# Will this change to a Trainium2 kernel pass its check?

The kernel runs 3 model parts in a row (glmedge, zamba, falcon3) on the 8 cores of one Trainium2 chip. It is written with Tile and Bass and kept as a source tree under src/, which a build step joins into one file. The check builds it, runs it in the instruction-level simulator with the race detector on, and compares the outputs with a reference. The source before the change passes.

## The change

~~~diff
--- a/src/common/exchange.py
+++ b/src/common/exchange.py
@@ -18,10 +18,11 @@
     def columns(self, b):
         mixg, mixs = self.k.t(f"mixg{b}")[:], self.k.t(f"mixs{b}")[:]
         self.gather(mixg.rearrange("p r h t -> p r (h t)"), mixs.rearrange("p h t -> p (h t)"))
-    def store(self, *pairs):
+    def store(self, order, *pairs):
         for arm in self.k.tc.SwitchCoreId([mybir.EngineType.SP]):
             for out, landed in pairs if arm.logical % CORES == 0 else ():
-                self.k.sp.dma_start(out=out.rearrange("p (r f) -> p r f", r=CORES), in_=landed)
+                out = out.rearrange(f"p (r f) -> {order}", r=CORES)
+                self.k.sp.dma_start(out=out, in_=landed.rearrange(f"p r f -> {order}"))
     def rows(self, layer, b):
         return self.k.outs[layer][b * 128 : (b + 1) * 128, :]
     def to_root(self, *pairs):
--- a/src/order2.py
+++ b/src/order2.py
@@ -102,7 +102,7 @@
         do(scan.links, 2, 2)
         do(gate.out, 1, 2, 3)
     x.scatter(t("recv1")[:], t("part1")[:])
-    x.store(*((x.rows(0, b), k.y[0][b]) for b in range(3)), (x.rows(1, 0), k.y[1][0]))
+    x.store("r p f", *((x.rows(0, b), k.y[0][b]) for b in range(3)), (x.rows(1, 0), k.y[1][0]))
     with section(k, "scores3") as do:
         do(qkv3.columns)
         do(keys.keys, 2)
@@ -127,6 +127,7 @@
         do(gate.leave, 2)
         do(out3.product)
     x.to_root((t("y3g")[:], t("y3s")[:]), (t("land")[:], t("res32")[:]), (k.y[1][1], t("res31")[:]))
-    x.store((k.outs[2][:, :], t("y3g")[:]), (x.rows(1, 2), t("land")[:]), (x.rows(1, 1), k.y[1][1]))
+    x.store("p r f", (k.outs[2][:, :], t("y3g")[:]), (x.rows(1, 2), t("land")[:]))
+    x.store("r p f", (x.rows(1, 1), k.y[1][1]))
     x.settle()
 
~~~

## Review

The change gives store an order string and uses it to rearrange both sides of each output DMA. How are store, to_root and settle written in src/common/exchange.py, and what memory and semaphores do they name?

~~~text
$ cat -n src/common/exchange.py | sed -n '1,70p'
1	from concourse import mybir
2	from concourse.libnrt import CoreAddress, get_dma_mask_from_physical, logical_to_physical_core_id
3	from src.common.types import CORES, GROUP, RAW
4	class Exchange:
5	    def __init__(self, k, buffers, rounds):
6	        self.k, self.turn, self.sent = k, 0, []
7	        self.cc = k.stack.enter_context(k.tc.collective(replica_groups=GROUP, shared_outs=buffers, sems=rounds))
8	    def send(self, out, src, **pattern):
9	        out, src = out.bitcast(RAW), src.bitcast(RAW)
10	        sem = self.cc.sems[self.turn]
11	        self.turn += 1
12	        inc = self.cc.remote_dma_broadcast_einops(out, src, remote_sem=sem, **pattern)
13	        self.cc.wait_inc(sem, inc, acquire=[out])
14	    def gather(self, out, mine):
15	        self.send(out, mine, repeat="R p f -> S p R f")
16	    def scatter(self, out, parts):
17	        self.send(out, parts, rearrange="R p S f -> S p R f")
18	    def columns(self, b):
19	        mixg, mixs = self.k.t(f"mixg{b}")[:], self.k.t(f"mixs{b}")[:]
20	        self.gather(mixg.rearrange("p r h t -> p r (h t)"), mixs.rearrange("p h t -> p (h t)"))
21	    def store(self, *pairs):
22	        for arm in self.k.tc.SwitchCoreId([mybir.EngineType.SP]):
23	            for out, landed in pairs if arm.logical % CORES == 0 else ():
24	                self.k.sp.dma_start(out=out.rearrange("p (r f) -> p r f", r=CORES), in_=landed)
25	    def rows(self, layer, b):
26	        return self.k.outs[layer][b * 128 : (b + 1) * 128, :]
27	    def to_root(self, *pairs):
28	        self.direct(pairs, lambda rank: [0], lambda rank: rank, range(CORES), lambda rank: rank == 0)
29	    def to_pair(self, out, mine):
30	        both = lambda rank: [rank - rank % 2, rank - rank % 2 + 1]
31	        self.direct([(out, mine)], both, lambda rank: rank % 2, None, lambda rank: True)
32	    def direct(self, pairs, targets, slot, senders, receives):
33	        sems = self.cc.sems[self.turn : self.turn + 2 * len(pairs)]
34	        self.turn += len(sems)
35	        self.sent += [(local, targets) for local in sems[1::2]]
36	        for arm in self.k.tc.SwitchCoreId([mybir.EngineType.Pool]):
37	            rank, core, mask = chip(arm)
38	            for (out, mine), sem, local in zip(pairs, sems[0::2], sems[1::2]):
39	                out, mine = out.bitcast(RAW), mine.bitcast(RAW)
40	                for to in targets(rank):
41	                    at, route = CoreAddress.from_physical(core(to)), mask(rank, to)
42	                    self.cc.remote_dma(out[:, slot(rank)], mine, remote_sem=sem, pid=at.pnc, routing_id=at.rid, dma_engine_mask=route, local_sem=local)
43	                if receives(rank):
44	                    total = sum(mask(src, rank).bit_count() for src in senders or targets(rank))
45	                    self.cc.wait_inc(sem, total, acquire=[out])
46	    def settle(self):
47	        for arm in self.k.tc.SwitchCoreId([mybir.EngineType.Pool]):
48	            rank, _, mask = chip(arm)
49	            for local, targets in self.sent:
50	                self.cc.wait_inc(local, sum(mask(rank, to).bit_count() for to in targets(rank)), block_collective=True)
51	def chip(arm):
52	    rank = arm.logical % CORES
53	    core = lambda r: logical_to_physical_core_id(arm.logical - rank + r, arm.node_id_4)
54	    return rank, core, lambda src, dst: get_dma_mask_from_physical(core(src), core(dst))
~~~

Lines 21 to 24 show store issuing DMAs on k.sp under arm.logical % CORES == 0, with landed unrearranged before the change. In the new order "r p f" the landed view no longer leads with the axis p. Store hands k.y buffers, y3g and land to the DMA, and their allocation is not shown yet. Where in src/ are y3g, land, outs, res31 and res32 declared or used?

~~~text
$ grep -rnE 'y3g|y3s|land\b|"land|\.outs|res3|\.y\[|\by=|\.y =' src
src/order2.py:55:    x.to_root(*((k.y[0][b], t(f"res2{b}")[:]) for b in range(3)))
src/order2.py:91:    x.to_root((k.y[1][0], t("res30")[:]))
src/order2.py:105:    x.store(*((x.rows(0, b), k.y[0][b]) for b in range(3)), (x.rows(1, 0), k.y[1][0]))
src/order2.py:106:    with section(k, "scores3") as do:
src/order2.py:129:    x.to_root((t("y3g")[:], t("y3s")[:]), (t("land")[:], t("res32")[:]), (k.y[1][1], t("res31")[:]))
src/order2.py:130:    x.store((k.outs[2][:, :], t("y3g")[:]), (x.rows(1, 2), t("land")[:]), (x.rows(1, 1), k.y[1][1]))
src/schedule.py:23:    k.y = [[k.nc.dram_tensor(f"y{layer}_{b}", [128, 8, 256], BF)[:] for b in BLOCKS] for layer in range(2)]
src/schedule.py:35:    buffers = [t(f"{name}{b}")[:] for name in ("mixg", "x1g", "recv") for b in BLOCKS] + [t(n)[:] for n in ("h3g", "q3g", "m3g", "y3g", "land")]
src/schedule.py:36:    k.exchange = Exchange(k, buffers + k.y[0] + k.y[1], 33)
src/common/ctx.py:7:        self.tc, self.nc, self.ins, self.outs, self.stack = tc, nc, ins, outs, stack
src/common/exchange.py:26:        return self.k.outs[layer][b * 128 : (b + 1) * 128, :]
src/zamba/gate.py:38:    ready = k.dve.tick(k.dve.scalar_tensor_tensor(t(f"res3{b}")[:], total, r, t(f"res2{b}")[:], ALU.mult, ALU.add))
src/zamba/gate.py:40:    k.now.post(f"res3{b}", ready)
src/zamba/plan.py:39:        a.place(f"res3{b}", m.A7 + 1536 + b * 512, [P, 256])
src/falcon3/hand.py:5:    t, x, pay, bank = k.t, k.t("res30")[:], k.t("pay3"), k.tr.hold(k.pe)
src/falcon3/hand.py:8:    k.pe.wait(*k.now.get("res30"))
src/falcon3/plan.py:16:    a.place("y3g", m.G_3 + 10496, [c.SEQ, 8, 256])
src/falcon3/plan.py:17:    a.place("land", m.A4, [P, 8, 256])
src/falcon3/plan.py:28:    a.place("y3s", o + 11872, [c.SEQ, 256])
src/falcon3/out.py:16:    full = k.pe.tick(k.pe.matmul(y, lhsT=t("pick")[:], rhs=t("res30")[:], start=False, stop=True))
src/falcon3/out.py:18:    ready = k.dve.tick(k.dve.tensor_copy(t("y3s")[:], y))
src/falcon3/out.py:20:    k.last("y3s", ready)
~~~

src/schedule.py line 23 makes each k.y a dram_tensor of [128, 8, 256], while src/falcon3/plan.py lines 16 and 17 place y3g and land with a.place; of these, only k.y gets "r p f". The new order puts r ahead of p on a landed view, so pages on partition placement in a DMA matter. Which docs lines speak of the partition axis, of DMA views or of descriptors?

~~~text
$ grep -rnE 'partition (dim|axis)|rearrange|descriptor|first (dim|axis)' docs
(library or docs, not printed)
~~~

The diff splits the last store in two, so the last copy gets its own SP switch. Where does lib/concourse define SwitchCoreId?

~~~text
$ grep -rnE 'SwitchCoreId|class .*Switch|_switch\b' lib/concourse
(library or docs, not printed)
~~~

The size and ring limits stay open for 8 by 128 pieces of 256 elements. Which lines of docs name ring capacity, descriptor limits, contiguity or element sizes for a DMA?

~~~text
$ grep -rnE '[Rr]ing (size|capacity|depth|is full)|512 ?B|non.contiguous|DRAM.?(->|to|→).?DRAM|max_dma_last_dim|16 (DMA )?(queues|engines|rings)|HWDGE.*(limit|max)|at most .* descriptors' docs
(library or docs, not printed)
~~~

The switch definition is at lib/concourse/tile.py 2623. Where does lib/concourse/tile.py define wait_inc?

~~~text
$ grep -rnE 'manual_schedule|def wait_inc|manual section|in_manual' lib/concourse/tile.py
(library or docs, not printed)
~~~

The docs grep pointed to docs/trainium-docs/engines/05-dma-engines.md lines 149 to 165 and 521, on how many engines a DMA uses. What do these lines give for the rule that picks the engines and for the per-engine limits?

~~~text
$ cat -n docs/trainium-docs/engines/05-dma-engines.md | sed -n '125,200p'
(library or docs, not printed)
~~~

The page on DMA engines says that the engine count is the largest k up to 16 that divides the sizes of both access patterns' slowest dimensions longer than 1 (as Bass emits them, and capped by sem_increment; some direct SWDGE copies on trn2 are an exception), and that on HWDGE the issuing sequencer posts the other 16 - k, so "r p f" gives at most eight engines if r stays outermost. The grep in lib/ pointed to lib/concourse/tile.py line 2623 for SwitchCoreId. What does its docstring state about several switches in a row on one engine, and about waits that reach across them?

~~~text
$ cat -n lib/concourse/tile.py | sed -n '2623,2700p'
(library or docs, not printed)
~~~

The SwitchCoreId docstring says that after the join each lane of a semaphore stands at the highest count that any arm reached, and the extra store adds one join. The grep in lib/concourse/tile.py pointed to line 727 for wait_inc, which direct calls with acquire=[out]. What does its docstring say about acquire and about accesses in a later switch?

~~~text
$ cat -n lib/concourse/tile.py | sed -n '727,805p'
(library or docs, not printed)
~~~

The wait_inc docstring states that accesses which this core makes later to a buffer named in acquire are held until the arrivals are in, and that, if the arms announced differing totals on a slot, a dependent behind the join is held for the highest of them. The docs grep pointed to docs/trainium-docs/engines/05-dma-engines.md lines 521 and 522, on engine spread and non-contiguous views. Do those rules refuse a DRAM copy that leads with a dimension of 8?

~~~text
$ cat -n docs/trainium-docs/engines/05-dma-engines.md | sed -n '508,535p'
(library or docs, not printed)
~~~

The docs page on DMA engines says an SBUF operand with whole-partition steps outside its first dimension is refused (exempt is a destination that goes by way of a DGE shape register), and that the blocking may be done on the DRAM side instead. The SwitchCoreId docstring covers joins without any limit on their number. The lanes that Tile assigns over the extra join stay open. Does the changed kernel pass the check?

## Verdict

1. The change alters store (src/common/exchange.py 21-24): both sides of a copy take one order. "r p f" serves k.y[0][0..2], k.y[1][0] and k.y[1][1]; y3g and land keep "p r f". The last copy gets its own SP switch.
2. Illegal view, the heaviest risk: an SBUF operand led by r would be refused. src/schedule.py 23 makes k.y DRAM tensors; src/falcon3/plan.py 16-17 place y3g and land in the arena, still led by p. Closed.
3. Values: rows and k.y both have steps of 2048, 256 and 1 for p, r and f, so the same permutation on both sides moves each element to its old place, once. Closed.
4. Engine spread: an outer 8 gives at most 8 engines, with 8 x 128 / 8 = 128 runs each, far under 65,535; the full count of 16 still means landed. Closed.
5. Reads of k.y: to_root (order2.py 55, 91, 129) acquires each whole buffer ahead of its store, and wait_inc makes later reads wait, also after a join. That the overlap test handles the reordered steps is likely, but has not been shown.
6. SP order: the three last copies keep their order. Semaphore rounds stay 33.
7. Open: Tile's DMA semaphores over one more join. The docstring's padding to the maximum makes a failure unlikely. Outcome: passes.

Forecast: passes.

## The check

~~~text
tile_stack_glmedge_zamba_falcon3.py: 44 modules, 1582 lines
Relative error of output 0 in the simulator: 4.263e-03
Relative error of output 1 in the simulator: 6.478e-03
Relative error of output 2 in the simulator: 7.307e-03
1 passed
~~~

## What the pass rests on

The changed kernel passed with relative errors of 4.263e-03, 6.478e-03 and 7.307e-03. The choice that weighed most was the order "p r f" for y3g and land, which lie in the arena. Is a store of those two in the order "r p f" refused, and by what message?

The order "p r f" for y3g and land keeps the partition axis p first in the views that the store DMA reads from the arena. The k.y buffers are DRAM tensors, so "r p f" is an ordinary stride order there. With "r p f" on y3g and land, r would lead and p would be a later dimension that steps whole partitions, which the docs page on DMA engines says bass refuses when the program is built. The kernel should therefore fail at the build, before the cores run.

~~~diff
--- a/src/order2.py
+++ b/src/order2.py
@@ -127,7 +127,7 @@
         do(gate.leave, 2)
         do(out3.product)
     x.to_root((t("y3g")[:], t("y3s")[:]), (t("land")[:], t("res32")[:]), (k.y[1][1], t("res31")[:]))
-    x.store("p r f", (k.outs[2][:, :], t("y3g")[:]), (x.rows(1, 2), t("land")[:]))
+    x.store("r p f", (k.outs[2][:, :], t("y3g")[:]), (x.rows(1, 2), t("land")[:]))
     x.store("r p f", (x.rows(1, 1), k.y[1][1]))
     x.settle()
 
~~~

The build should refuse the kernel at the store of y3g in src/common/exchange.py, likely with a message on an SBUF-side DMA operand whose later dimension steps partitions; the simulator likely does not start.

~~~text
tile_stack_glmedge_zamba_falcon3.py: 44 modules, 1582 lines
src/main.py:34: in tile_stack_glmedge_zamba_falcon3_kernel
src/schedule.py:17: in schedule__run
src/order2.py:130: in order2__layer2
src/common/exchange.py:25: in store
E   AssertionError: Cannot rearrange SBTensorHandle or PSumTensorHandle across different partitions
1 failed
~~~

## Why

In src/common/exchange.py, store applies one order to both sides of each copy. For k.y, made with dram_tensor in src/schedule.py, "r p f" permutes both sides alike, so elements keep their places; y3g and land, placed by src/falcon3/plan.py, keep p leading. That version passed. With "r p f" on those two as well, and nothing else changed, the build stopped in store at line 25, which rearranges landed; y3g was the first pair, so land was not reached. The runs do not isolate the separate last store or the waits on k.y.

The forecast build failure came, but its message slipped: it named a DMA operand, whereas the AssertionError refuses the rearrange of a tensor handle across different partitions.

In these versions, stores of y3g and land held with p leading, the store of y3g failed with r leading, and stores of k.y held with either.

Read before the verdict: src/common/exchange.py:1-70, docs/trainium-docs/engines/05-dma-engines.md:125-200, lib/concourse/tile.py:2623-2700, lib/concourse/tile.py:727-805, docs/trainium-docs/engines/05-dma-engines.md:508-535.
